# Will this change to a Trainium2 kernel pass its check?

The kernel runs 3 model parts in a row (olmo, olmoed, whisper) on the 8 cores of one Trainium2 chip. It is written with Tile and Bass and kept as a source tree under src/, which a build step joins into one file. The check builds it, runs it in the instruction-level simulator with the race detector on, and compares the outputs with a reference. The source before the change passes.

## The change

~~~diff
--- a/src/olmo/ffn.py
+++ b/src/olmo/ffn.py
@@ -50,8 +50,10 @@
     for q in range(FT // 2):
         for n in range(4):
             down_sum(k, ps[n], i, n, range(2 * q, 2 * q + 2))
+        yield
     for n in range(4):
         down_copy(k, ps[n], i, n, copies[n])
+    yield
 def down_units(k, i, banks, copies):
     def half(n, h):
         k.fill.flush()
--- a/src/olmo/loads.py
+++ b/src/olmo/loads.py
@@ -31,7 +31,8 @@
     for lo, hi in zip(cuts, cuts[1:]):
         for j in range(2):
             t = k.tile(f"w{'gu'[j]}{lo}", [P, hi - lo, 2, F], area="gate_up")
-            k.gu_loads.append(Load((t, views[j][:, lo:hi, :, :])))
+            parts = ((t, t[:, r - lo], views[j][:, r]) for r in range(lo, hi))
+            k.gu_loads.append(Load(*parts, piece=2048))
             for r in range(lo, hi):
                 k.wgu[j, r], k.wgu_tile[j, r] = t[:, r - lo, :, :], t
     k.wd = [k.tile(f"wd{q}", [P, 2, D], area="down") for q in range(4)]
--- a/src/olmo/stages.py
+++ b/src/olmo/stages.py
@@ -66,18 +66,21 @@
     values(k, 0)
     for h in range(H):
         probabilities(k, 0, h)
-    query_or_key(k, "k", 1, range(13, KT))
     probs_T(k, 0)
     send_mix(k, 0)
+    query_or_key(k, "k", 1, range(13, KT))
     send_statistics(k, 1)
     k.stream(k.gu_loads[2:4], behind=k.ex.let_go(k.mixT[0][0:1, 0, 0:1]), depth=DEPTH)
-    late_constants(k)
     values(k, 1)
-def second_attention(k):
+def output_projection(k):
     act, dve = copies(k, "AD")
+    k.x2T = [k.tile(f"x2T{i}", [P, KT, P], area="over", at=4 * i) for i in range(NT)]
+    o_project(k, 0)
+    k.stream(k.gu_loads[4:], behind=k.ex.let_go(k.ys[0][0:1, 0:1]), depth=DEPTH)
     qk_scales(k, 1)
     kh, qh = scale_keys(k, 1), scale_queries(k, 1)
     open_scores(k, 1)
+    x_part(k, 0)
     heads_T(k, kh, k.kT, 1, 3, dve)
     heads_T(k, qh, k.qT, 1, 0, act)
     scores(k, 1)
@@ -85,54 +88,54 @@
     for h in range(H):
         maxima(k, 1, h)
         exps(k, 1, h)
-def output_projection(k):
-    k.x2T = [k.tile(f"x2T{i}", [P, KT, P], area="over", at=4 * i) for i in range(NT)]
-    o_project(k, 0)
+    keep_warm_in(k, 4, k.x2ps[0, 0][:])
     for h in range(H):
         probabilities(k, 1, h)
     probs_T(k, 1)
     send_mix(k, 1)
-    x_part(k, 0)
-    k.stream([*k.gu_loads[4:], *k.down_loads], behind=k.ex.let_go(k.ys[0][0:1, 0:1]), depth=DEPTH)
-    keep_warm_in(k, 6, k.x2ps[0, 0][:])
+    k.stream(k.down_loads, depth=DEPTH)
+    late_constants(k)
 def hidden(k):
     y_norm(k, 0)
     y_part(k, 0)
     gate_up_open(k, 0)
-    gate_up(k, 0, range(0, 3))
+    gate_up(k, 0, range(0, 9))
     o_project(k, 1)
     load_own_rows(k)
-    gate_up(k, 0, range(3, 4))
+    gate_up(k, 0, range(9, 11))
     x_part(k, 1)
-    gate_up(k, 0, range(4, 9))
-    y_norm(k, 1)
-    y_part(k, 1)
-    gate_up_open(k, 1)
-    for t in range(9, 14):
-        gate_up(k, 0, (t,))
-        gate_up(k, 1, (t - 9,))
+    gate_up(k, 0, range(11, 14))
     k.nc.scalar.preload_act_table_set("silu_and_others")
     finish_hidden(k, 0, range(14, KT))
     k.nc.scalar.preload_act_table_set("natural_log_exp_and_others")
     for i in range(NT):
         k.ex.send(k.y_own[i][:], k.ys[i][:], "part0", rearrange="R (S t) c -> S (t R) c")
-    gate_up(k, 1, (5,))
 def first_sums(k):
     k.tile("late", [P, 4, CW], F32, area="over", at=24)
     k.part = [[k.tile(f"part{i}_{n}", [P, 512], area="over", at=12 + 4 * i + n) for n in range(4)] for i in range(NT)]
-    down_by_arrival(k, 0, (0, 1, 2, 3), copies(k, "ADAD"))
+    down = down_by_arrival(k, 0, (0, 1, 2, 3), copies(k, "ADAD"))
+    for _ in range(2):
+        next(down)
+    y_norm(k, 1)
+    y_part(k, 1)
+    gate_up_open(k, 1)
+    gate_up(k, 1, (0,))
+    next(down)
+    gate_up(k, 1, (1,))
+    next(down)
+    next(down)
     k.ex.arrive("part0")
     return k.ex.let_go(*(t[0:1, 0:1] for t in k.part[0]))
 def first_rows(k, next_x):
-    gate_up(k, 1, range(6, 10))
+    gate_up(k, 1, range(2, 6))
     square_rows(k, fold_partials(k, 0, 1), 0)
     own_sums(k, 0, 0)
     own_rows(k, 0)
-    gate_up(k, 1, (10,))
+    gate_up(k, 1, (6,))
     norm_and_add(k, 0, 2, k.tile("rows0", [P, CW])[:])
     rows_to_all(k, k.rows0[:], next_x)
     sent = k.ex.let_go(k.rows0[0:1, 0:1])
-    gate_up(k, 1, range(11, 14))
+    gate_up(k, 1, range(7, 14))
     k.nc.scalar.preload_act_table_set("silu_and_others")
     finish_hidden(k, 1, range(14, KT))
     k.nc.scalar.preload_act_table_set("natural_log_exp_and_others")
--- a/src/olmoed/attention.py
+++ b/src/olmoed/attention.py
@@ -17,7 +17,7 @@
     sum_squares(k, k.st[:, i : i + 1], k.ps_qk[i][:], k.tile(f"st_junk{i}", [T, DC], F32, "early")[:], k.rstd[:])
 def send_row_sums(k):
     ps, mine = k.turn([2, T]), k.tile("st_mine", [2, T], F32, "early")
-    send_sums(k, ps[:], mine[:], k.st[:], k.st_every[:], "sums")
+    return send_sums(k, ps[:], mine[:], k.st[:], k.st_every[:], "sums")
 def turn_heads(k, i):
     tmp = [k.tile(f"rot_{m}", TURNS, F32, "junk", at=n) for n, m in enumerate("ab")]
     k.qk[i] = k.tile(f"qk{i}", TURNS, area="early")
--- a/src/olmoed/loads.py
+++ b/src/olmoed/loads.py
@@ -15,32 +15,37 @@
         *((k.gqk_row, k.gqk_row[:, i], as_row(ins[g])) for i, g in enumerate(("g_qn", "g_kn"))),
         (k.g_m_rows, ins["g_m"].rearrange("(n a j f) -> a n j f", n=8, a=16, j=8)),
     )
+def blocks(t, src):
+    return Load(*((t, t[:, b], block) for b, block in enumerate(src)))
 def gate_up_loads(k, c, names, experts=range(XC)):
     loads = []
     for n in names:
         for e in experts:
             at = 8 * e + 32 * (n == "w_up")
             src = k.ins[n][e].rearrange("(c i p j) f -> c i p j f", c=2, i=4, j=2)
-            for i in range(4):
-                t = k.w[n, e, c, i] = k.tile(f"{n}{e}_{c}{i}", [128, 2, F], area=f"gu{c}", at=at + 2 * i)
-                loads.append(Load((t, src[c, i])))
+            for h in range(2):
+                t = k.tile(f"{n}{e}_{c}{h}", [128, 2, 2, F], area=f"gu{c}", at=at + 4 * h)
+                loads.append(blocks(t, [src[c, 2 * h + i] for i in range(2)]))
+                for i in range(2):
+                    k.w[n, e, c, 2 * h + i] = t[:, i]
     return loads
 def down_loads(k):
     loads = []
     for x in range(XT):
         src = k.ins["w_down"][x].rearrange("(h p j) f -> h p j f", h=2, j=2)
-        for h in range(2):
-            t = k.tile(f"wd{x}_{h}", [128, 2, DT], area="gu0", at=4 * x + 2 * h)
-            loads.append(Load((t, src[h])))
-            for j in range(2):
-                k.wd[x, 2 * h + j] = t[:, j]
+        for hs in [(0, 1)] if x < XT - 1 else [(0,), (1,)]:
+            t = k.tile(f"wd{x}_{hs[0]}", [128, len(hs), 2, DT], area="gu0", at=4 * x + 2 * hs[0])
+            loads.append(blocks(t, [src[h] for h in hs]))
+            for h in hs:
+                for j in range(2):
+                    k.wd[x, 2 * h + j] = t[:, h - hs[0], j]
     return loads
 def head_loads(k, name):
     src, w, loads = k.ins[name].rearrange("(b p i) n -> b p i n", b=4, i=4), [], []
-    for b in range(4):
-        t = k.tile(f"{name}_{b}", [128, 4, DC], area="attn")
-        loads.append(Load((t, src[b])))
-        w += [t[:, i] for i in range(4)]
+    for h in range(2):
+        t = k.tile(f"{name}_{h}", [128, 2, 4, DC], area="attn")
+        loads.append(blocks(t, [src[2 * h + b] for b in range(2)]))
+        w += [t[:, b, i] for b in range(2) for i in range(4)]
     setattr(k, name, w)
     return loads
 def out_loads(k):
--- a/src/olmoed/stages.py
+++ b/src/olmoed/stages.py
@@ -6,7 +6,7 @@
 from src.olmoed.config import DC, F, T
 from src.olmoed.constants import own_tokens, spread_expert_gain, spread_gates, spread_input_gain
 from src.olmoed.experts import exchange_hidden, gate_up_half, gather_tokens, hidden, token_rms
-from src.olmoed.loads import down_loads
+from src.olmoed.loads import down_loads, expert_loads
 from src.olmoed.outproj import send_partial_rows, send_residual_rows
 from src.olmoed.qkv import input_rms, project, transpose_x
 from src.olmoed.routing import assign_slots, count_tokens, slot_scales, slots_on_partitions
@@ -24,7 +24,8 @@
     for i, w in enumerate((k.w_q, k.w_k)):
         project(k, k.ps_qk[i][:], w)
         row_sum(k, i)
-    send_row_sums(k)
+    sent = send_row_sums(k)
+    k.stream(expert_loads(k), behind=sent)
     for i in range(2):
         turn_heads(k, i)
     project(k, k.ps_v[:], k.w_v)
--- a/src/schedule.py
+++ b/src/schedule.py
@@ -25,16 +25,15 @@
         olmo_stages.start(olmo)
         olmo_stages.queries_and_keys(olmo)
         olmo_stages.attention(olmo)
-        olmo_stages.second_attention(olmo)
         olmo_stages.output_projection(olmo)
         olmoed_constants(olmoed)
         olmoed.stream([olmoed_loads.small_load(olmoed)])
         olmo_stages.hidden(olmo)
         sent = olmo_stages.first_sums(olmo)
         loads = olmoed_loads.attention_loads(olmoed)
-        olmoed.stream(loads[:5], behind=sent)
+        olmoed.stream(loads[:2], behind=sent)
         sent = olmo_stages.first_rows(olmo, olmoed.x)
-        olmoed.stream(loads[5:] + olmoed_loads.expert_loads(olmoed), behind=sent)
+        olmoed.stream(loads[2:], behind=sent)
         olmoed.fill = olmo.fill
         olmoed_plan.receive(olmoed, olmo)
         olmoed_stages.prepare(olmoed)
~~~

## Review

The diff moves loads, a projection stage and partial sums across src/olmo and src/olmoed, and regroups loads into larger tiles. What order do the stages in lines 1 to 80 of src/olmo/stages.py set?

~~~text
$ cat -n src/olmo/stages.py | sed -n '1,80p'
1	from src.common.handover import rows_to_all
2	from src.common.isa import F32, P
3	from src.common.order import Fill
4	from src.common.products import copies, keep_warm, keep_warm_in
5	from src.common.rope import spread_angles
6	from src.olmo.attention import (
7	    exps, heads_T, maxima, open_scores, probabilities, probs_T, qk_scales, scale_keys, scale_queries, scores, send_mix, softmax_tiles,
8	)
9	from src.olmo.config import CW, H, KT, NT, T
10	from src.olmo.constants import first_constants, gain_rows, late_constants, spread_gains
11	from src.olmo.ffn import down_by_arrival, down_units, finish_hidden, gate_up, gate_up_open
12	from src.olmo.final import fold_partials, norm_and_add, square_rows
13	from src.olmo.loads import ffn_loads, first_loads, load_own_rows, o_loads
14	from src.olmo.oproj import o_project, own_rows, own_sums, x_part, y_norm, y_part
15	from src.olmo.plan import DEPTH, receive_again
16	from src.olmo.qkv import query_or_key, rope_tables, rope_tiles, send_statistics, transpose_x, values
17	def start(k):
18	    k.y_all, k.y_own = (k.y_all0, k.y_all1), (k.y_own0, k.y_own1)
19	    k.mix_all, k.ssq_all = (k.mix_all0, k.mix_all1), (k.ssq_all0, k.ssq_all1)
20	    receive_again(k)
21	    k.fill = Fill()
22	    k.value_loads = first_loads(k)
23	    k.nc.scalar.preload_act_table_set("natural_log_exp_and_others")
24	    k.c.build()
25	    first_constants(k)
26	    k.tile("xT", [P, KT, T], area="xT")
27	    k.tiles("stat", NT, [P, 2], F32)
28	    k.tile("qT", [P, H, T], area="attn")
29	    k.tile("kT", [P, H, T], area="attn")
30	    k.tiles("v", NT, [P, CW])
31	    k.maps("qkv", "rsc", "sm", "sc", "pr", "pn", "pts", "mixT", "x2ps", "yn", "ys", "gu", "hT", "fs", "own_ss")
32	    k.gu_fresh = set()
33	    rope_tiles(k)
34	def queries_and_keys(k):
35	    keep_warm(k, 10, 7)
36	    transpose_x(k, 0)
37	    keep_warm(k, 5, 7)
38	    query_or_key(k, "q", 0, range(0, 8))
39	    spread_angles(k, k.bank(3, [P, NT, 2, 64], F32, "ang"), "rows")
40	    spread_gains(k, 4)
41	    gain_rows(k, 6)
42	    ffn_loads(k)
43	    for i in range(NT):
44	        rope_tables(k, i)
45	    query_or_key(k, "q", 0, range(8, KT))
46	    query_or_key(k, "k", 0)
47	    sent = send_statistics(k, 0)
48	    k.stream([*k.value_loads, *o_loads(k), *k.gu_loads[:2]], behind=sent, depth=DEPTH)
49	    transpose_x(k, 1)
50	    query_or_key(k, "q", 1)
51	    query_or_key(k, "k", 1, range(0, 8))
52	def attention(k):
53	    act, dve = copies(k, "AD")
54	    qk_scales(k, 0)
55	    kh, qh = scale_keys(k, 0), scale_queries(k, 0)
56	    open_scores(k, 0)
57	    query_or_key(k, "k", 1, range(8, 13))
58	    heads_T(k, kh, k.kT, 0, 3, dve)
59	    heads_T(k, qh, k.qT, 0, 0, act)
60	    scores(k, 0)
61	    softmax_tiles(k, 0)
62	    for h in range(H):
63	        maxima(k, 0, h)
64	    for h in range(H):
65	        exps(k, 0, h)
66	    values(k, 0)
67	    for h in range(H):
68	        probabilities(k, 0, h)
69	    query_or_key(k, "k", 1, range(13, KT))
70	    probs_T(k, 0)
71	    send_mix(k, 0)
72	    send_statistics(k, 1)
73	    k.stream(k.gu_loads[2:4], behind=k.ex.let_go(k.mixT[0][0:1, 0, 0:1]), depth=DEPTH)
74	    late_constants(k)
75	    values(k, 1)
76	def second_attention(k):
77	    act, dve = copies(k, "AD")
78	    qk_scales(k, 1)
79	    kh, qh = scale_keys(k, 1), scale_queries(k, 1)
80	    open_scores(k, 1)
~~~

What do lines 81 to 147 of src/olmo/stages.py do with tiles in the area called over, and how is down_by_arrival consumed before the change?

~~~text
$ cat -n src/olmo/stages.py | sed -n '81,147p'
81	    heads_T(k, kh, k.kT, 1, 3, dve)
82	    heads_T(k, qh, k.qT, 1, 0, act)
83	    scores(k, 1)
84	    softmax_tiles(k, 1)
85	    for h in range(H):
86	        maxima(k, 1, h)
87	        exps(k, 1, h)
88	def output_projection(k):
89	    k.x2T = [k.tile(f"x2T{i}", [P, KT, P], area="over", at=4 * i) for i in range(NT)]
90	    o_project(k, 0)
91	    for h in range(H):
92	        probabilities(k, 1, h)
93	    probs_T(k, 1)
94	    send_mix(k, 1)
95	    x_part(k, 0)
96	    k.stream([*k.gu_loads[4:], *k.down_loads], behind=k.ex.let_go(k.ys[0][0:1, 0:1]), depth=DEPTH)
97	    keep_warm_in(k, 6, k.x2ps[0, 0][:])
98	def hidden(k):
99	    y_norm(k, 0)
100	    y_part(k, 0)
101	    gate_up_open(k, 0)
102	    gate_up(k, 0, range(0, 3))
103	    o_project(k, 1)
104	    load_own_rows(k)
105	    gate_up(k, 0, range(3, 4))
106	    x_part(k, 1)
107	    gate_up(k, 0, range(4, 9))
108	    y_norm(k, 1)
109	    y_part(k, 1)
110	    gate_up_open(k, 1)
111	    for t in range(9, 14):
112	        gate_up(k, 0, (t,))
113	        gate_up(k, 1, (t - 9,))
114	    k.nc.scalar.preload_act_table_set("silu_and_others")
115	    finish_hidden(k, 0, range(14, KT))
116	    k.nc.scalar.preload_act_table_set("natural_log_exp_and_others")
117	    for i in range(NT):
118	        k.ex.send(k.y_own[i][:], k.ys[i][:], "part0", rearrange="R (S t) c -> S (t R) c")
119	    gate_up(k, 1, (5,))
120	def first_sums(k):
121	    k.tile("late", [P, 4, CW], F32, area="over", at=24)
122	    k.part = [[k.tile(f"part{i}_{n}", [P, 512], area="over", at=12 + 4 * i + n) for n in range(4)] for i in range(NT)]
123	    down_by_arrival(k, 0, (0, 1, 2, 3), copies(k, "ADAD"))
124	    k.ex.arrive("part0")
125	    return k.ex.let_go(*(t[0:1, 0:1] for t in k.part[0]))
126	def first_rows(k, next_x):
127	    gate_up(k, 1, range(6, 10))
128	    square_rows(k, fold_partials(k, 0, 1), 0)
129	    own_sums(k, 0, 0)
130	    own_rows(k, 0)
131	    gate_up(k, 1, (10,))
132	    norm_and_add(k, 0, 2, k.tile("rows0", [P, CW])[:])
133	    rows_to_all(k, k.rows0[:], next_x)
134	    sent = k.ex.let_go(k.rows0[0:1, 0:1])
135	    gate_up(k, 1, range(11, 14))
136	    k.nc.scalar.preload_act_table_set("silu_and_others")
137	    finish_hidden(k, 1, range(14, KT))
138	    k.nc.scalar.preload_act_table_set("natural_log_exp_and_others")
139	    down_units(k, 1, (6, 7), copies(k, "ADAD"))
140	    return sent
141	def last_rows(k):
142	    k.ex.arrive("part1")
143	    own_sums(k, 1, 5)
144	    own_rows(k, 1)
145	    square_rows(k, fold_partials(k, 1, 5), 1)
146	    norm_and_add(k, 1, 5, k.out_all[:, 0, :])
147	    k.ex.to_rank0(k.out_all, "rows1")
~~~

The stages file places x2T, late and part tiles at offsets in one area. What do the functions of src/olmo/ffn.py allocate and which banks do they hold, in gate_up_open, down_by_arrival and finish_hidden?

~~~text
$ cat -n src/olmo/ffn.py | sed -n '1,65p'
1	from src.common.isa import AF, ALU, F32, P
2	from src.common.order import Pipeline
3	from src.common.products import contract
4	from src.olmo.config import FT, KT
5	from src.olmo.plan import GU_BANKS
6	def gate_up_open(k, i):
7	    k.gu[i] = [k.bank(b, [P, 2, 2, P], F32, f"gu{i}") for b in GU_BANKS[i]]
8	    k.gu_fresh |= {(i, b) for b in range(FT // 2)}
9	def gate_up(k, i, ts):
10	    for t in ts:
11	        for m in range(FT):
12	            for j in range(2):
13	                gate_up_step(k, i, j, t, m)
14	def gate_up_step(k, i, j, t, m):
15	    b, h = divmod(m, 2)
16	    fresh = (i, b) in k.gu_fresh
17	    k.gu_fresh.discard((i, b))
18	    weight, out = k.wgu[j, t // 2][:, t % 2, m * P : (m + 1) * P], k.gu[i][b][:, j, h]
19	    return k.nc.tensor.matmul(out, weight, k.x2T[i][:, t], start=fresh, stop=t == KT - 1, skip_group_check=True)
20	def finish_hidden(k, i, ts):
21	    nc = k.nc
22	    k.hT[i] = [k.tile(f"hT{i}_{b}", [P, 2, P], area="over", at=8 + 2 * i + b / 2) for b in range(FT // 2)]
23	    sg = [k.tile(f"sg{j}", [P, 2, P], F32) for j in range(2)]
24	    weights = list({id(w): w for w in (k.wgu_tile[j, t // 2] for t in ts for j in range(2))}.values())
25	    with Pipeline(k, f"gu{i}", "summed", "gated", "ready") as p:
26	        for b, ps in enumerate(k.gu[i]):
27	            last = b == FT // 2 - 1
28	            for h in range(2):
29	                for t in ts:
30	                    for j in range(2):
31	                        mm = gate_up_step(k, i, j, t, 2 * b + h)
32	            p.signal("summed", mm, [*weights, k.x2T[i]] if last else ())
33	            p.wait(nc.scalar, "summed")
34	            if b >= 2:
35	                p.wait(nc.scalar, "ready", b - 1)
36	            p.signal("gated", nc.scalar.activation(sg[b % 2][:], ps[:, 0], AF.Silu))
37	            p.wait(nc.vector, "gated")
38	            out = nc.vector.tensor_tensor(out=k.hT[i][b][:], in0=ps[:, 1], in1=sg[b % 2][:], op=ALU.mult)
39	            p.signal("ready", out, [k.hT[i][b], ps, *(sg if last else ())])
40	        p.wait(nc.gpsimd, "summed", 1)
41	def down_sum(k, ps, i, n, ms):
42	    hidden = lambda m: k.hT[i][m // 2][:, m % 2]
43	    weight = lambda m: k.wd[m // 2][:, m % 2, 512 * n : 512 * (n + 1)]
44	    contract(k, ps[:], hidden, weight, ms, ms[0] == 0, ms[-1] == FT - 1)
45	def down_copy(k, ps, i, n, copy):
46	    copy(k.part[i][n][:], ps[:])
47	    k.ex.send(k.part_all[i][:, 512 * n : 512 * (n + 1)], k.part[i][n][:], f"part{i}", rearrange="R (S t) f -> S (R t) f")
48	def down_by_arrival(k, i, banks, copies):
49	    ps = [k.bank(b, [P, 512], F32, "dn") for b in banks]
50	    for q in range(FT // 2):
51	        for n in range(4):
52	            down_sum(k, ps[n], i, n, range(2 * q, 2 * q + 2))
53	    for n in range(4):
54	        down_copy(k, ps[n], i, n, copies[n])
55	def down_units(k, i, banks, copies):
56	    def half(n, h):
57	        k.fill.flush()
58	        if h == 0:
59	            k.dn = k.bank(banks[n % 2], [P, 512], F32, "dn")
60	        down_sum(k, k.dn, i, n, range(4 * h, 4 * h + 4))
61	        if h == 1:
62	            k.fill.later(down_copy, k, k.dn, i, n, copies[n])
63	    for n in range(4):
64	        for h in range(2):
65	            k.fill.add(half, n, h)
~~~

Generator use of down_by_arrival has to fit its yields. Which areas and banks does src/olmo/plan.py declare, and at what sizes?

~~~text
$ cat -n src/olmo/plan.py | sed -n '1,43p'
1	from src.common.arena import Span
2	from src.common.exchange import Phase
3	from src.common.isa import BF, CORES, F32, P
4	from src.olmo.config import CW, H, YW
5	AREAS = {
6	    "gate_up": Span("low"),
7	    "attn": Span("mid", 0, 12),
8	    "down": Span("mid", over=("attn",)),
9	    "x": Span("high", 0, 8),
10	    "xT": Span("high", 8, 8),
11	    "rope": Span("high", 16, 14),
12	    "rows": Span("high", 30, 2),
13	    "over": Span("turn"),
14	    "const": Span("const", 4.5, 1.25),
15	    "recv": Span("rest", 4, 18.5),
16	    "small": Span("rest", 30),
17	}
18	GU_BANKS = ((0, 1, 2, 3), (4, 5, 6, 7))
19	PHASE = Phase(
20	    "recv",
21	    {
22	        "y_all0": ([P, CORES, YW], F32),
23	        "y_all1": ([P, CORES, YW], F32),
24	        "y_own0": ([P, YW], F32),
25	        "y_own1": ([P, YW], F32),
26	        "ssq_all0": ([2 * CORES, P], F32),
27	        "ssq_all1": ([2 * CORES, P], F32),
28	        "mix_all0": ([P, CORES, H, P],),
29	        "mix_all1": ([P, CORES, H, P],),
30	    },
31	    sets=("ssq0", "ssq1", "mix0", "mix1"),
32	    reuse={
33	        "y0": "ssq0", "sums": "ssq0", "rows1": "ssq0", "y1": "ssq1", "part1": "ssq1",
34	        "part0": "mix0", "parts": "mix0", "hidden": "mix0", "x": "mix1", "x2": "mix1",
35	    },
36	)
37	def flat(t):
38	    t = t[:].rearrange("p r c -> p (r c)").bitcast(BF) if len(t.shape) == 3 else t[:].rearrange("p r h t -> p (r h t)")
39	    return t[:, 0 : CORES * CW]
40	def receive_again(k):
41	    k.part_all = [flat(k.mix_all0), flat(k.y_all0)]
42	    k.out_all = k.mix_all1[:].rearrange("p r h t -> p r (h t)")
43	DEPTH = 4
~~~

Those files showed x2T, hT, part and late at fixed offsets of the over area, gate and up banks 0 to 7, and sets reused between exchanges. Which banks and area offsets do the projection functions take?

~~~text
$ cat -n src/olmo/oproj.py | sed -n '1,51p'
1	from src.common.isa import AF, ALU, AX, BF, CORES, F32, P
2	from src.common.norms import inv_rms
3	from src.common.products import copies, identity_products
4	from src.olmo.config import CW, D, EPS, H, KT, YC, YW
5	def o_project(k, i):
6	    nc = k.nc
7	    ps = [k.bank(4 * i + b, [P, P], F32, "y") for b in (3, 0)]
8	    for t in range(KT):
9	        for c in range(2):
10	            mix, weight = k.mix_all[i][:, t // H, t % H, :], k.wo[:, t, c * P : (c + 1) * P]
11	            nc.tensor.matmul(ps[c][:], mix, weight, start=t == 0, stop=t == KT - 1)
12	    ys = k.tile(f"ysend{i}", [P, YW], F32)
13	    yb = ys[:, 0:YC].bitcast(BF)
14	    junk = k.tile("junk", [P, P])
15	    for c in range(2):
16	        nc.scalar.activation(junk[:], ps[c][:], AF.Square, accum_out=ys[:, YC + c : YC + c + 1])
17	        d = slice((1 - c) * P, (2 - c) * P)
18	        nc.vector.tensor_tensor(out=yb[:, d], in0=ps[1 - c][:], in1=k.ga[:, d], op=ALU.mult)
19	    k.ys[i] = ys
20	    k.ex.swap(k.y_all[i][:], ys[:], f"y{i}", repeat="R p c -> S p R c")
21	def blocks(src, q):
22	    return [src(r)[:, i::2] for r, i in (divmod(4 * q + j, 2) for j in range(4))]
23	def x_part(k, i):
24	    for q, b in enumerate((1, 2, 3, 0)):
25	        ps = k.x2ps[i, q] = k.bank(4 * i + b, [P, 4, P], F32, "x2")
26	        identity_products(k, ps, blocks(lambda r: k.x[i][:, r * CW : (r + 1) * CW], q), last=False)
27	def y_norm(k, i):
28	    v, ya = k.nc.vector, k.y_all[i]
29	    st = k.tile(f"n2_{i}", [P, 2], F32)
30	    v.tensor_reduce(out=st[:, 0:1], in_=ya[:, :, YC:YW], axis=AX.XY, op=ALU.add)
31	    inv_rms(k, st[:, 1:2], st[:, 0:1], EPS, 1.0 / D)
32	    yn = k.yn[i] = k.tile(f"yn{i}", [P, CORES, CW], area="over", at=12 + 4 * i)
33	    for q in range(4):
34	        rr = slice(2 * q, 2 * q + 2)
35	        v.tensor_scalar(out=yn[:, rr, :], in0=ya[:, rr, 0:YC].bitcast(BF), scalar1=st[:, 1:2], scalar2=None, op0=ALU.mult)
36	def y_part(k, i):
37	    for q, copy in enumerate(copies(k, "AADD")):
38	        ps = k.x2ps[i, q]
39	        identity_products(k, ps, blocks(lambda r: k.yn[i][:, r, :], q), first=False)
40	        copy(k.x2T[i][:, 4 * q : 4 * q + 4], ps[:])
41	def own_sums(k, i, bank):
42	    ps = k.own_ss[i] = k.bank(bank, [P, 1], F32, "oss")
43	    for c in range(YC, YW):
44	        k.nc.tensor.matmul(ps[:], k.blk[:], k.y_own[i][:, c : c + 1], start=c == YC, stop=c == YW - 1)
45	def own_rows(k, i):
46	    yo = k.y_own[i]
47	    ss = k.tile(f"oss{i}", [P, 1], F32)
48	    inv_rms(k, ss[:], k.own_ss[i][:], EPS, 1.0 / D)
49	    k.nc.vector.scalar_tensor_tensor(
50	        out=k.late[:, i, :], in0=yo[:, 0:YC].bitcast(BF), scalar=ss[:], in1=k.xown[:, i, :], op0=ALU.mult, op1=ALU.add
51	    )
~~~

The placement of the second attention now follows o_project of token half 0. Which banks and areas do scores, softmax, probabilities and send_mix in src/olmo/attention.py hold?

~~~text
$ cat -n src/olmo/attention.py | sed -n '1,54p'
1	from src.common.isa import AF, ALU, BF, F32, P
2	from src.common.norms import inv_rms
3	from src.common.products import contract, copies, transposed
4	from src.common.softmax import exponents, normalize, row_max
5	from src.olmo.config import CW, D, E, EPS, H, SM_SCALE, tokens
6	def qk_scales(k, i):
7	    ps, rsc = k.bank(4 * i, [P, 2], F32, "tot"), k.tile(f"rsc{i}", [P, 2], F32)
8	    k.nc.tensor.matmul(ps[:], k.ssq_all[i][:], k.sel2[:], start=True, stop=True)
9	    inv_rms(k, rsc[:], ps[:], EPS, 1.0 / D)
10	    k.rsc[i] = rsc
11	def scale_queries(k, i):
12	    qh = k.tile(f"qh{i}", [P, CW], area="attn")
13	    k.nc.scalar.activation(qh[:], k.turned["q", i][:].rearrange("p n e -> p (n e)"), AF.Copy, scale=k.rsc[i][:, 0:1])
14	    return qh
15	def scale_keys(k, i):
16	    kh = k.tile(f"kh{i}", [P, CW], area="attn")
17	    src = k.turned["k", i][:].rearrange("p n e -> p (n e)")
18	    eng = (k.nc.vector, k.nc.gpsimd)[i]
19	    eng.tensor_scalar(out=kh[:], in0=src, scalar1=k.rsc[i][:, 1:2], scalar2=SM_SCALE, op0=ALU.mult, op1=ALU.mult)
20	    return kh
21	def heads_T(k, src, dst, i, bank, copy):
22	    ps = k.bank(4 * i + bank, [P, H, P], BF, "ht")
23	    transposed(k, dst[:, :, tokens(i)], ps, [src[:, h * E : (h + 1) * E] for h in range(H)], copy)
24	def open_scores(k, i):
25	    k.sc[i] = [k.bank(4 * i + 1 + h, [P, (i + 1) * P], F32, "sc") for h in range(H)]
26	    for ps in k.sc[i]:
27	        k.nc.tensor.matmul(ps[:, i * P :], k.c.ident[:], k.c.causal[:], start=True, stop=False, skip_group_check=True)
28	def scores(k, i):
29	    for h, ps in enumerate(k.sc[i]):
30	        k.nc.tensor.matmul(ps[:], k.qT[:, h, tokens(i)], k.kT[:, h, 0 : (i + 1) * P], start=False, stop=True, skip_group_check=True)
31	def softmax_tiles(k, i):
32	    k.sm[i] = k.tile(f"sm{i}", [P, 8], F32)
33	    k.pr[i] = k.tile(f"prob{i}", [P, H, (i + 1) * P], F32, area="attn")
34	    k.pn[i] = k.tile(f"probn{i}", [P, H, (i + 1) * P], area="attn")
35	def maxima(k, i, h):
36	    row_max(k, k.sm[i][:, h : h + 1], k.sc[i][h][:])
37	def exps(k, i, h):
38	    exponents(k, k.pr[i][:, h, :], k.sc[i][h][:], k.sm[i][:, h : h + 1], k.sm[i][:, 2 + h : 3 + h])
39	def probabilities(k, i, h):
40	    st, eng = k.sm[i], k.nc.gpsimd if (i, h) == (0, 0) else k.nc.vector
41	    normalize(k, k.pn[i][:, h, :], k.pr[i][:, h, :], st[:, 2 + h : 3 + h], st[:, 4 + h : 5 + h], eng)
42	def probs_T(k, i):
43	    n = i + 1
44	    k.pts[i] = [k.tile(f"pts{i}{h}", [P, n, P], area="attn") for h in range(H)]
45	    for h, t in enumerate(k.pts[i]):
46	        ps = k.bank(4 * i + (3, 0)[h], [P, n, P], BF, "pt")
47	        transposed(k, t[:], ps, [k.pn[i][:, h, tokens(r)] for r in range(n)], k.nc.vector.tensor_copy)
48	def send_mix(k, i):
49	    mt = k.mixT[i] = k.tile(f"mixT{i}", [P, H, P], area="attn")
50	    for h, copy in enumerate(copies(k, "AD")):
51	        ps = k.bank(4 * i + 1 + h, [P, P], F32, "mx")
52	        contract(k, ps[:], lambda r: k.v[r][:, h * E : (h + 1) * E], lambda r: k.pts[i][h][:, r, :], range(i + 1))
53	        copy(mt[:, h, :], ps[:])
54	    k.ex.swap(k.mix_all[i][:], mt[:], f"mix{i}", repeat="R p h t -> S p R h t")
~~~

Exchange sets decide which count a wait meets. How do send, arrive and let_go in src/common/exchange.py count and wait?

~~~text
$ cat -n src/common/exchange.py | sed -n '1,80p'
1	from contextlib import contextmanager
2	from typing import NamedTuple
3	import concourse.bass as bass
4	from src.common.isa import BF, CHIP, CORES, ENG
5	from src.common.route import ALL_ENGINES, ARMS, PORTS, Core, port_rows
6	GATHER = "R p f -> S p R f"
7	GATHER_ROWS = "R p f -> S (R p) f"
8	class Phase(NamedTuple):
9	    area: str
10	    buffers: dict
11	    sets: tuple
12	    reuse: dict = {}
13	    def tiles(self, k):
14	        return [k.tile(name, shape, *(dtype or (BF,)), area=self.area) for name, (shape, *dtype) in self.buffers.items()]
15	class Exchange:
16	    def __init__(self, tc):
17	        self.tc, self.cc, self.phases = tc, None, 0
18	    @contextmanager
19	    def phase(self, phase, shared):
20	        self.phases += 1
21	        with self.tc.collective(replica_groups=CHIP, shared_outs=[t[:] for t in shared], sems=len(phase.sets)) as self.cc:
22	            self.sems, self.reuse = dict(zip(phase.sets, self.cc.sems)), phase.reuse
23	            self.sent, self.opened, self.arrived, self.counts = {}, {}, {}, {}
24	            yield
25	    def _sem(self, name):
26	        own = self.reuse.get(name, name)
27	        if name not in self.opened:
28	            before = [n for n in self.opened if self.reuse.get(n, n) == own]
29	            between = lambda n: self.opened[n] > self.arrived[before[-1]] and n in self.arrived
30	            assert not before or any(between(n) for n in self.sent if n not in before), f"{name}: semaphore of {before[-1]} in use"
31	            self.opened[name] = len(self.opened) + len(self.arrived)
32	        return self.sems[own]
33	    def _await(self, name, inc, dsts):
34	        sem = self._sem(name)
35	        self.cc.wait_inc(sem, inc, acquire=dsts)
36	        self.arrived[name] = len(self.opened) + len(self.arrived)
37	        self.counts[name] = inc + max((n for other, n in self.counts.items() if self._sem(other) is sem), default=0)
38	    def send(self, dst, src, name, **pattern):
39	        assert name not in self.arrived, f"{name} has arrived"
40	        sem, (incs, dsts) = self._sem(name), self.sent.setdefault(name, ([], []))
41	        incs.append(self.cc.remote_dma_broadcast_einops(dst, src, remote_sem=sem, **pattern))
42	        dsts.append(dst)
43	    def arrive(self, name):
44	        incs, dsts = self.sent[name]
45	        self._await(name, sum(incs), dsts)
46	    def swap(self, dst, src, name, **pattern):
47	        self.send(dst, src, name, **pattern)
48	        self.arrive(name)
49	    def let_go(self, *places):
50	        return [self.tc.nc.gpsimd.tensor_copy(place, place) for place in places][-1]
51	    def gate(self, name):
52	        assert self.phases == 1, "only the first phase starts at 0"
53	        return self._sem(name).sem, self.counts[name]
54	    def _arms(self):
55	        for arm in self.tc.SwitchCoreId(engines=[ENG.Pool], n=ARMS):
56	            yield Core(arm)
57	    def to_rank0(self, slots, name):
58	        sem = self._sem(name)
59	        for core in self._arms():
60	            if core.rank:
61	                to, slot = core.peer(0), slots[:, core.rank, :]
62	                self.cc.remote_dma(slot, slots[:, 0, :], remote_sem=sem, pid=to.pid, routing_id=to.rid, dma_engine_mask=to.mask)
63	            else:
64	                total = sum(core.mask(r, 0).bit_count() for r in range(1, CORES))
65	                self.cc.wait_inc(sem, total, acquire=[slots[:, 1:, :]])
66	    def to_pair(self, moves, name, acquire):
67	        sem, share = self._sem(name), PORTS // len(moves)
68	        for core in self._arms():
69	            assert core.peer(core.rank ^ 1).mask == ALL_ENGINES
70	            dsts = [core.dst(core.rank ^ 1, dst, sem) for dst, _ in moves]
71	            masks = [((1 << share) - 1) << (share * i) for i in range(len(moves))]
72	            self.cc.remote_dma_fused([
73	                bass.RemoteDMATransfer(dma_engine_mask=mask, srcs=[bass.Src(src)], dsts=[dst])
74	                for mask, dst, (_, src) in zip(masks, dsts, moves)
75	            ])
76	        self._await(name, PORTS, acquire)
77	    def to_team(self, every, src, name, team):
78	        sem, busy = self._sem(name), 4
79	        for core in self._arms():
80	            me, pieces = core.rank % team, [[] for _ in range(PORTS)]
~~~

The lines of the stages and projection files place part1 at 16 to 20 of area over, where y_norm(1) puts yn1, and the change creates part1 first; a parallel risk is wd over attn. Does the Tile library allocate at the tile call or at first use?

~~~text
$ grep -rnE 'first (use|write|access)|def tile\(|def tile_critical|lazy|lazily|overlap|tile_release' docs
(library or docs, not printed)
~~~

The regrouped loads fill larger tiles. What are the full contents of src/olmoed/loads.py before the change, including attention_loads and expert_loads?

~~~text
$ cat -n src/olmoed/loads.py | sed -n '1,54p'
1	from src.common.rope import angle_load
2	from src.common.stream import Load, as_row
3	from src.olmoed.config import D, DC, DT, F, HL, KT, X, XC, XT
4	def small_load(k):
5	    ins = k.ins
6	    k.maps("w", "wd")
7	    k.tile("g_a_rows", [16, 4, 8, 4], area="rows")
8	    k.tile("gate_rows", [16, 8, X], area="rows")
9	    k.tile("g_m_rows", [16, 8, 8, 2], area="rows")
10	    k.tile("gqk_row", [1, 2, DC], area="rows")
11	    return Load(
12	        (k.g_a_rows, ins["g_a"].rearrange("(b a j f) -> a b j f", b=4, a=16, j=8)),
13	        *angle_load(k, "rows", 1).parts,
14	        (k.gate_rows, ins["gates"].rearrange("(a j) f -> a j f", a=16)),
15	        *((k.gqk_row, k.gqk_row[:, i], as_row(ins[g])) for i, g in enumerate(("g_qn", "g_kn"))),
16	        (k.g_m_rows, ins["g_m"].rearrange("(n a j f) -> a n j f", n=8, a=16, j=8)),
17	    )
18	def gate_up_loads(k, c, names, experts=range(XC)):
19	    loads = []
20	    for n in names:
21	        for e in experts:
22	            at = 8 * e + 32 * (n == "w_up")
23	            src = k.ins[n][e].rearrange("(c i p j) f -> c i p j f", c=2, i=4, j=2)
24	            for i in range(4):
25	                t = k.w[n, e, c, i] = k.tile(f"{n}{e}_{c}{i}", [128, 2, F], area=f"gu{c}", at=at + 2 * i)
26	                loads.append(Load((t, src[c, i])))
27	    return loads
28	def down_loads(k):
29	    loads = []
30	    for x in range(XT):
31	        src = k.ins["w_down"][x].rearrange("(h p j) f -> h p j f", h=2, j=2)
32	        for h in range(2):
33	            t = k.tile(f"wd{x}_{h}", [128, 2, DT], area="gu0", at=4 * x + 2 * h)
34	            loads.append(Load((t, src[h])))
35	            for j in range(2):
36	                k.wd[x, 2 * h + j] = t[:, j]
37	    return loads
38	def head_loads(k, name):
39	    src, w, loads = k.ins[name].rearrange("(b p i) n -> b p i n", b=4, i=4), [], []
40	    for b in range(4):
41	        t = k.tile(f"{name}_{b}", [128, 4, DC], area="attn")
42	        loads.append(Load((t, src[b])))
43	        w += [t[:, i] for i in range(4)]
44	    setattr(k, name, w)
45	    return loads
46	def out_loads(k):
47	    k.w_o = [k.tile(f"w_o{h}", [128, D], area="attn") for h in range(HL)]
48	    return [Load((t, k.ins["w_o"][128 * h : 128 * h + 128, :]), piece=2048) for h, t in enumerate(k.w_o)]
49	def attention_loads(k):
50	    return [x for n in ("w_q", "w_k", "w_v") for x in head_loads(k, n)] + out_loads(k)
51	def expert_loads(k):
52	    return gate_up_loads(k, 0, ("w_gate",), (2, 3)) + gate_up_loads(k, 0, ("w_up",))
53	def late_expert_loads(k):
54	    return gate_up_loads(k, 0, ("w_gate",), (0, 1)) + gate_up_loads(k, 1, ("w_gate", "w_up"))
~~~

k.w now holds slices instead of tiles. How does src/olmoed/experts.py use k.w, in particular in tile lists handed to a Pipeline signal?

~~~text
$ cat -n src/olmoed/experts.py | sed -n '1,61p'
1	from src.common.isa import AF, ALU, BF, F32, bcast_mid
2	from src.common.norms import inv_rms, sum_squares
3	from src.common.order import Pipeline
4	from src.common.place import of_member
5	from src.common.products import copies, keep_warm, transposed
6	from src.olmoed.config import CAP, D, DT, EPS, F, T, TEAM, XC
7	def gathered(k, n, i, rhs, ps):
8	    b, j = divmod(4 * n + i, 2)
9	    return k.nc.tensor.matmul(ps, lhsT=k.x2[:, 256 * b + j : 256 * (b + 1) : 2], rhs=rhs, start=True, stop=True)
10	def gather_tokens(k):
11	    k.hT = [k.tile(f"hT{n}", [128, 4, XC * CAP], area="late") for n in range(4)]
12	    banks = [k.turn([128, 4, 128]) for _ in range(4)]
13	    with Pipeline(k, "gather", "filled", "emptied") as p:
14	        for n in range(4):
15	            for i in range(4):
16	                mm = gathered(k, n, i, k.take[:], banks[n][:, i])
17	            p.signal("filled", mm)
18	            p.wait(k.nc.vector, "filled")
19	            gain = bcast_mid(k.gm[:, 4 * n : 4 * n + 4], 128)
20	            out = k.nc.vector.tensor_tensor(out=k.hT[n][:], in0=banks[n][:], in1=gain, op=ALU.mult)
21	            p.signal("emptied", out, [k.hT[n], banks[n], *([k.x2_tile, k.take, k.gm] if n == 3 else ())])
22	def token_rms(k):
23	    nc = k.nc
24	    k.tile("rstd2", [T, 1], F32, "slots")
25	    sum_squares(k, k.rstd2[:], k.x2, k.tile("sq_junk2", [T, D], area="tail")[:])
26	    inv_rms(k, k.rstd2[:], k.rstd2[:], EPS, 1.0 / D)
27	    nc.scalar.preload_act_table_set("silu_and_others")
28	    nc.scalar.copy(out=k.tile("x2_cols", [T, DT], area="cols")[:], in_=k.x2[:, of_member(k, DT, TEAM)])
29	def gate_up_half(k, c, wait=0):
30	    for n, (ps, name) in enumerate(((k.ps_g, "w_gate"), (k.ps_u, "w_up"))):
31	        if n:
32	            keep_warm(k, wait, "warm")
33	        alone = [(j, XC - 1, h) for h in range(2) for j in range(8)] if n and c else []
34	        order = [(j, e, h) for j in range(8) for e in range(XC) for h in range(2)]
35	        for j, e, h in [x for x in order if x not in alone] + alone:
36	            s, split = slice(CAP * e, CAP * (e + 1)), n == 1 and e == XC - 1
37	            if h and not split:
38	                continue
39	            cols = slice(F // 2 * h, F // 2 * (h + 1)) if split else slice(0, F)
40	            k.nc.tensor.matmul(
41	                (k.ps_last[h] if split else ps)[s, :],
42	                lhsT=k.hT[2 * c + j // 4][:, j % 4, s], rhs=k.w[name, e, c, j // 2][:, j % 2, cols],
43	                start=(c == 0 and j == 0), stop=(c == 1 and j == 7),
44	            )
45	def hidden(k):
46	    nc = k.nc
47	    act, hid = k.tile("act", [128, F], F32, "late"), k.tile("hid", [128, F], area="late")
48	    nc.scalar.activation(out=act[:], in_=k.ps_g[:], func=AF.Silu, scale=k.r_slot[:])
49	    most, last = slice(0, CAP * (XC - 1)), slice(CAP * (XC - 1), CAP * XC)
50	    left, right = slice(0, F // 2), slice(F // 2, F)
51	    for rows, cols, ps in ((most, slice(0, F), k.ps_u), (last, left, k.ps_last[0]), (last, right, k.ps_last[1])):
52	        nc.vector.scalar_tensor_tensor(
53	            out=hid[rows, cols], in0=ps[rows], scalar=k.gr_slot[rows], in1=act[rows, cols], op0=ALU.mult, op1=ALU.mult
54	        )
55	    k.tile("hidT", [128, 4, 128], area="late")
56	    for n, copy in enumerate(copies(k, "DA")):
57	        transposed(k, k.hidT[:, 2 * n : 2 * n + 2], k.turn([128, 2, 128], BF), [hid[:, 256 * n + i : 256 * (n + 1) : 2] for i in range(2)], copy)
58	def exchange_hidden(k):
59	    src = k.hidT[:].rearrange("p k c -> p (k c)")
60	    k.nc.scalar.copy(out=k.hid_all[:, of_member(k, 1, TEAM)], in_=src.unsqueeze(1))
61	    k.ex.to_team(k.hid_all, src, "hidden", TEAM)
~~~

Line 48 of docs/trainium-docs/programming-models/02-tile.md speaks of tiles placed by hand. Does an overlapping placed tile wait by write order, which decides part1 and yn1?

~~~text
$ cat -n docs/trainium-docs/programming-models/02-tile.md | sed -n '44,72p'
(library or docs, not printed)
~~~

By that page, the first write to a tile placed with offset= waits for the last use of whatever was written before it on the same bytes, so yn1 and part1 depend on the order of writes: yn1 is written in y_norm(1), part1 later in down_units(1). Sizes of the second layer matter too. What are XT, XC, F, DT and DC in src/olmoed/config.py, so that the regrouped tile sizes can be compared with their offsets?

~~~text
$ cat -n src/olmoed/config.py | sed -n '1,24p'
1	from src.common.isa import ALL8, CORES, shards
2	T = 128
3	D = 2048
4	DC = D // CORES
5	TR = T // CORES
6	HL = 2
7	HD = 128
8	X = 32
9	XC = X // CORES
10	TEAM = 4
11	XT = XC * TEAM
12	DT = D // TEAM
13	F = 512
14	CAP = 32
15	KT = D // 128
16	EPS = 1e-05
17	SCORE_SCALE = 0.088388348
18	STEP = 7
19	def input_shard_spec():
20	    return {
21	        **shards("w_q w_k w_v", "w_o", "g_qn g_kn"),
22	        **dict.fromkeys(("w_gate", "w_up"), (ALL8, None, None)),
23	        "w_down": ("core_a", None, ("core_b", "hbm")),
24	    }
~~~

src/olmoed/config.py gives F 512, D 2048, DC 256, XT 16 and DT 512, so the regrouped tiles keep their bytes. No fresh hazard was found to fire; src/common/handover.py and the banks of src/olmo/final.py were not opened. Does the changed kernel pass?

## Verdict

1. The change moves o_project(0) ahead of the second attention and x_part(0) into it, after open_scores(1), y_norm(1) and y_part(1) into first_sums, splits the weight streams, groups loads and issues expert_loads later.
2. Weightiest risk: part1 tiles (area over, 16 to 20 KiB) are created before yn1 (12 + 4 = 16 KiB). For placed tiles the order of first writes decides the waits (02-tile.md line 48). yn1 is written in y_norm(1) and read in y_part(1); part1 is written in down_units(1) afterwards. No cycle.
3. Banks: o_project(0) and x_part(0) use 0 to 3; second attention uses 4 to 7. The banks of down_by_arrival(0) are 0 to 3, while x2ps[1] and then gu1 keep 4 to 7.
4. Five next calls match four yields plus the last, so the copies are emitted before arrive.
5. Sets: y0 opens after mix0 arrived, y1 after mix1, part0 after y1, so the order of swaps on each shared set stays guarded by an arrived exchange.
6. down_loads (mid, over attn) are streamed after send_mix(1), the last attn user in the olmo stages read.
7. Head tiles are 2*4*256*2 = 4096 bytes, two per weight; regrouped expert tiles 2*2*512*2 = 4096 bytes at steps of 4 KiB, except wd15_0 and wd15_1, which stay at 2048 bytes. experts.py indexes slices.
8. Still open: banks inside final.py, likely unchanged.

Forecast: passes.

## The check

~~~text
tile_stack_olmo_olmoed_whisper.py: 49 modules, 2271 lines
Relative error of output 0 in the simulator: 4.606e-03
Relative error of output 1 in the simulator: 5.824e-03
Relative error of output 2 in the simulator: 6.945e-03
1 passed
~~~

## What the pass rests on

The verdict run printed 1 passed, with relative errors up to 6.945e-03, so the changed kernel passes. Its down_loads stream stands alone after send_mix(1). Does the kernel still build if that one stream is issued before probabilities(1) instead, while its place on the attn bytes stays?

The stream of down_loads after send_mix(1) guards the bytes at 64 to 76 KiB, shared by area down and area attn in src/olmo/plan.py. If it is issued before probabilities(1), the wd tiles take the bytes first. probn1, written next in probabilities, and then the pts1 and mixT1 tiles must wait until wd0 or wd1 has its last use in the down sums, which depend on the attention output through send_mix(1) and PE order. That is a cycle of tile slots, so Tile's scheduler should refuse the build with a deadlock.

~~~diff
--- a/src/olmo/stages.py
+++ b/src/olmo/stages.py
@@ -89,11 +89,11 @@
         maxima(k, 1, h)
         exps(k, 1, h)
     keep_warm_in(k, 4, k.x2ps[0, 0][:])
+    k.stream(k.down_loads, depth=DEPTH)
     for h in range(H):
         probabilities(k, 1, h)
     probs_T(k, 1)
     send_mix(k, 1)
-    k.stream(k.down_loads, depth=DEPTH)
     late_constants(k)
 def hidden(k):
     y_norm(k, 0)
~~~

Likely a deadlock at the build, reported by Tile's scheduler as waits for tile slots or releases that involve a wd tile and an attn tile such as probn1; the 8 cores should never run.

~~~text
tile_stack_olmo_olmoed_whisper.py: 49 modules, 2271 lines
E   concourse.bass_interp.DeadlockException: Deadlock detected!
E   Tile wd0_318 (needed by I-4834, InstRemoteWaitInc from src/common/stream.py:25) is waiting for a slot of tag 'wd0_65536' of pool 'arena' (bufs=1); live tiles on the bytes of that tag's free slots: prob1_694.
E   If tiles on the same bytes must be live at the same time, give one of them other bytes, for example with offset= or a larger ring window.
Core 0 deadlocked waiting for tile slot wd0_318 (space=SB, bytes=1048576, tag=Some("wd0_65536_arena_95")) in I-4834
(cores stuck: [0]; every core's waits and its program are in check.log)
1 failed
~~~

## Why

The verdict, passes, held: the check printed 1 passed. In src/olmo/plan.py area down lies over area attn, and the changed output_projection streams down_loads after send_mix(1). Moving that stream before probabilities(1) failed at the build: wd0 waited for a slot while prob1 was live. That run bears out this placement; the runs do not isolate the order of yn1 and part1, the exchange sets or the regrouped loads.

The forecast deadlock came, but its cause slipped in saying that the wd tiles take the bytes first: exps had already written prob1, and probabilities had yet to read it.

In these runs, streaming down_loads after send_mix(1), as the source before the change also does, held, and streaming them between exps(1) and probabilities(1) failed.

Read before the verdict: src/olmo/stages.py:1-80, src/olmo/stages.py:81-147, src/olmo/ffn.py:1-65, src/olmo/plan.py:1-43, src/olmo/oproj.py:1-51, src/olmo/attention.py:1-54, src/common/exchange.py:1-80, src/olmoed/loads.py:1-54, src/olmoed/experts.py:1-61, docs/trainium-docs/programming-models/02-tile.md:44-72, src/olmoed/config.py:1-24.
